# Will this change to a Trainium2 kernel pass its check?

The kernel runs 3 model parts in a row (gpt2xl, stablelm, starcoder3) on the 8 cores of one Trainium2 chip. It is written with Tile and Bass and kept as a source tree under src/, which a build step joins into one file. The check builds it, runs it in the instruction-level simulator with the race detector on, and compares the outputs with a reference. The source before the change passes.

## The change

~~~diff
--- a/src/gpt2xl/attention.py
+++ b/src/gpt2xl/attention.py
@@ -5,8 +5,7 @@
 from src.gpt2xl.config import DH, HEADS, HW
 BANK_KEYS = 512
 def head(core, h):
-    low, high = slice(0, DH), slice(DH, 2 * DH)
-    return ((core.sb("qk0")[low, :], core.sb("k0")[:]), (core.sb("qk0")[high, :], core.sb("k21")[high, :]), (core.sb("qk1")[low, :], core.sb("k21")[low, :]))[h]
+    return core.sb(f"q{h}"), core.sb("k01" if h < 2 else "k2")
 def scores(core, i, h, bank):
     nc, n = core.nc, (i + 1) * P
     q, k = head(core, h)
--- a/src/gpt2xl/head24.py
+++ b/src/gpt2xl/head24.py
@@ -2,7 +2,7 @@
 from src.common.cost import act, dve, product
 from src.common.softmax import weights
 from src.common.weave import On, Side, Take
-from src.gpt2xl.config import A, B, DH, KT, krows
+from src.gpt2xl.config import A, B, DH, KT
 BANK_KEYS = 512
 def project(core, c):
     nc, g, w, n = core.nc, core.vec["gh"], core.sb("w24"), c.own
@@ -14,17 +14,15 @@
     acc = core.ps(bank, [P, n])
     yield On("pe", KT * product(n))
     for k in range(KT):
-        r = krows(k)
-        nc.tensor.matmul(acc[:], lhsT=w[0:r, k, 0:P], rhs=own[0:r, k, :], start=k == 0, stop=k == KT - 1)
+        nc.tensor.matmul(acc[:], lhsT=w[:, k, 0:P], rhs=own[:, k, :], start=k == 0, stop=k == KT - 1)
     yield Side("dve", dve(n))
-    nc.vector.tensor_scalar(qk[:], acc[:], g.col("qk24"), core.sb("qscale")[:, 1:2], ALU.add, ALU.mult)
+    nc.vector.tensor_scalar(qk[:], acc[:], g.col("qk24"), core.sb("qscale")[:, 2:3], ALU.add, ALU.mult)
     core.give(bank)
     bank = yield Take("turn")
     acc = core.ps(bank, [n, DH])
     yield On("pe", KT * product(DH))
     for k in range(KT):
-        r = krows(k)
-        nc.tensor.matmul(acc[:], lhsT=own[0:r, k, :], rhs=w[0:r, k, P : P + DH], start=k == 0, stop=k == KT - 1)
+        nc.tensor.matmul(acc[:], lhsT=own[:, k, :], rhs=w[:, k, P : P + DH], start=k == 0, stop=k == KT - 1)
     yield On("dve", dve(DH))
     nc.vector.tensor_copy(out=v[:], in_=acc[:])
     core.give(bank)
@@ -60,7 +58,7 @@
     yield On("pe", len(blocks) * product(DH))
     for j, (x, r, _) in enumerate(blocks):
         nc.tensor.matmul(mix[:], lhsT=pt[0 : x.own, j, :], rhs=core.sb(f"v24_{x.name}")[:, r, :], start=j == 0, stop=j == len(blocks) - 1)
-    out, outT = core.sb(f"mix24_{c.name}", [n, DH]), core.sb(f"mix24T_{c.name}", [DH, n])
+    out, outT = core.sb(f"mix24_{c.name}", [n, DH]), core.sb(f"mix24T_{c.name}")
     yield On("dve", 150 + dve(DH))
     nc.vector.reciprocal(sm[:, 4:5], sm[:, 4:5])
     nc.vector.tensor_scalar(out[:], mix[:], sm[:, 4:5], None, ALU.mult)
@@ -70,6 +68,6 @@
     yield On("pe", product(P))
     nc.tensor.transpose(t[:], out[:], core.consts.ident[0:n, 0:n])
     yield On("dve", dve(n))
-    nc.vector.tensor_scalar(outT[:], t[:], g.col("v24", 0, DH), None, ALU.add)
+    nc.vector.tensor_scalar(outT[0:DH, :], t[:], g.col("v24", 0, DH), None, ALU.add)
     core.give(bank)
 
--- a/src/gpt2xl/loads.py
+++ b/src/gpt2xl/loads.py
@@ -23,7 +23,11 @@
     pool.memset(table[DH:P, 1::2], 1.0)
     pool.tensor_copy(out=core.sb("parity", [P, 1], F32)[:], in_=table[:, core.own("gpsimd", 1)])
 def clear(core):
-    core.nc.vector.memset(core.sb("wo", [P, KT, DP])[:, :, D:DP], 0.0)
+    wo = core.sb("wo", [P, KT, DP])
+    core.nc.vector.memset(wo[:, :, D:DP], 0.0)
+    core.nc.vector.memset(wo[DH:P, KT - 1, 0:D], 0.0)
+    for c in (A, B):
+        core.nc.vector.memset(core.sb(f"mix24T_{c.name}", [P, c.own])[DH:P, :], 0.0)
     for name in ("x_own", *(f"xn{i}" for i in range(4))):
         core.nc.gpsimd.memset(core.sb(name, [96 if name == "x_own" else P, DP])[:, D:DP], 0.0)
 def rows(core, tiles):
@@ -41,7 +45,7 @@
 def query_vectors(core):
     q, k = (given(core)[f"b_{n}"][core.own("scalar", HW)] for n in "qk")
     core.vec["gq"] = Vectors(core, "gq", [
-        ("qk0", 1, [(0, 0, q[0:P])]), ("qk1", 1, [(0, 0, q[P:HW]), (0, DH, k[0:DH])]), ("qk2", 1, [(0, 0, k[DH:HW])]),
+        ("qk0", 1, [(0, 0, q[0:P])]), ("qk1", 1, [(0, 0, k[0:P])]), ("qk2", 1, [(0, 0, q[P:HW]), (0, DH, k[P:HW])]),
     ], core.nc.scalar, core.nc.vector)
 def head_vectors(core):
     v = given(core)
@@ -56,12 +60,14 @@
     core.vec["g2"] = Vectors(core, "g2", [(n, FT if n == "b_up" else KT, split(v[n], P)) for n in ("g_m", "b_m", "b_up", "b_down")], core.nc.gpsimd)
 def queries_keys(core):
     nc, w = core.nc, core.sb("wqk", [P, KT, 2 * HW])
+    for t in (w, core.sb("wv", [P, KT, HW]), core.sb("w24", [P, KT, HW])):
+        nc.gpsimd.memset(t[LAST:P, KT - 1, :], 0.0)
     for i, n in enumerate("qk"):
         tiles_in(lambda out, in_: nc.sync.dma_start(out=out, in_=in_), w[:, :, i * HW : (i + 1) * HW], core.ins[f"{LAYER}w_{n}"][:, core.own("sync", HW)])
 def values(core):
-    tiles_in(lambda out, in_: core.nc.sync.dma_start(out=out, in_=in_), core.sb("wv", [P, KT, HW])[:], core.ins[LAYER + "w_v"][:, core.own("sync", HW)])
+    tiles_in(lambda out, in_: core.nc.sync.dma_start(out=out, in_=in_), core.sb("wv")[:], core.ins[LAYER + "w_v"][:, core.own("sync", HW)])
 def head24(core, n):
-    i, w24 = "qkv".index(n), core.sb("w24", [P, KT, HW])
+    i, w24 = "qkv".index(n), core.sb("w24")
     tiles_in(lambda out, in_: core.nc.sync.dma_start(out=out, in_=in_), w24[:, :, i * DH : (i + 1) * DH], core.ins[f"{LAYER}w_{n}"][:, HEADS * 8 * DH : D])
 def outputs(core):
     wo, src, quarter = core.sb("wo"), core.ins[LAYER + "w_o"], D // 4
@@ -75,9 +81,12 @@
     return core.stream.load(tile, [main, (tile[0:last, full, 0:cols], src[full * P : full * P + last, :])], urgent)
 def mlp(core):
     up = core.sb("wup", [P, KT, F])
+    core.nc.vector.memset(up[LAST:P, KT - 1, :], 0.0)
     return mlp_part(core, up, "w_up", KT - 1, F, LAST, True)
 def mlp_down(core):
     dn = core.sb("wdn", [P, FT, DP])
     core.nc.vector.memset(dn[:, :, D:DP], 0.0)
+    for rows in (slice(F % P, 2 * (F % P)), slice(2 * (F % P), P)):
+        core.nc.vector.memset(dn[rows, FT - 1, 0:D], 0.0)
     return mlp_part(core, dn, "w_down", FT - 1, D, F % P, False)
 
--- a/src/gpt2xl/mlp.py
+++ b/src/gpt2xl/mlp.py
@@ -3,7 +3,7 @@
 from src.common.gemm import gemm
 from src.common.norm import norm
 from src.common.weave import Either, Gap, On, Side, Wait
-from src.gpt2xl.config import A, B, EPS, FT, KT, LAST, frows, krows
+from src.gpt2xl.config import A, B, EPS, FLAST, FT, KT, LAST, frows
 from src.gpt2xl.qkv import tokens_of
 GELU_SET = "gelu_apprx_tanh_and_others"
 def norm2(core, c):
@@ -21,6 +21,9 @@
 def up(core, c, late):
     nc, g, h, w = core.nc, core.vec["g2"], tokens_of(core, "h2", c), core.sb("wup")
     hid = core.sb(f"hid_{c.name}", [P, FT, c.n])
+    yield On("dve", 400)
+    for rows in (slice(FLAST, 2 * FLAST), slice(2 * FLAST, P)):
+        nc.vector.memset(hid[rows, FT - 1, :], 0.0)
     def gelu(m, src):
         r = frows(m)
         core.use_table(GELU_SET)
@@ -33,7 +36,7 @@
             yield Side("act", act(c.n))
             gelu(m, ps)
         core.give(bank)
-    yield from gemm(core, c.banks, FT, KT, c.n, lambda m, k: w[0 : krows(k), k, m * P : m * P + frows(m)], lambda k: h[0 : krows(k), :, k, :], evacuate, frows)
+    yield from gemm(core, c.banks, FT, KT, c.n, lambda m, k: w[:, k, m * P : m * P + frows(m)], lambda k: h[:, :, k, :], evacuate, frows)
     if late:
         for i in B.tiles:
             yield Wait(f"soft{i}")
@@ -52,8 +55,8 @@
             core.copy(engine, to[:, :, m, :], ps.rearrange("p (s t) -> p s t", t=c.own))
             core.give(bank)
         def lhsT(m, k, first=first):
-            return w[0 : frows(k), k, (first + m) * P : (first + m + 1) * P]
-        yield from gemm(core, c.banks, last - first, FT, c.n, lhsT, lambda k: hid[0 : frows(k), k, :], evacuate)
+            return w[:, k, (first + m) * P : (first + m + 1) * P]
+        yield from gemm(core, c.banks, last - first, FT, c.n, lhsT, lambda k: hid[:, k, :], evacuate)
         core.weave.done[f"made{part}_{c.name}"] = core.weave.now
         yield Gap(dve(c.n))
         name = f"part{part}_{c.name}"
--- a/src/gpt2xl/oproj.py
+++ b/src/gpt2xl/oproj.py
@@ -1,13 +1,12 @@
 from src.common.core import ALU, BANK, F32, P
 from src.common.cost import dve, product
 from src.common.weave import On, Take
-from src.gpt2xl.config import DH, KT
+from src.gpt2xl.config import KT
 def passes(core, c):
     got = core.sb(f"got_{c.name}")[:].rearrange("p (r two) (j t) -> p r two j t", two=2, j=2)
     thirds = core.sb(f"thirds_{c.name}", [P, 4, c.own])
     core.nc.vector.tensor_tensor(thirds[:], got[:, :, 0, 1, :], got[:, :, 1, 1, :], ALU.add)
-    out = [(P, r, got[:, r // 2, r % 2, 0, :]) for r in range(8)] + [(P, 8 + r, thirds[:, r, :]) for r in range(4)]
-    return out + [(DH, 12, core.sb(f"mix24T_{c.name}")[:])]
+    return [*((r, got[:, r // 2, r % 2, 0, :]) for r in range(8)), *((8 + r, thirds[:, r, :]) for r in range(4)), (12, core.sb(f"mix24T_{c.name}")[:])]
 def project(core, c):
     nc, w, n = core.nc, core.sb("wo"), c.own
     x2, res = core.sb(f"x2_{c.name}", [P, KT, n], F32), core.sb("xres")
@@ -16,11 +15,11 @@
     for first in range(0, KT, each):
         bank = yield Take(c.banks)
         open_sums.append((range(first, min(KT, first + each)), bank, core.ps(bank, [P, each, n])))
-    for i, (rows, tile, mix) in enumerate(todo):
+    for i, (tile, mix) in enumerate(todo):
         for tiles, _, acc in open_sums:
             yield On("pe", len(tiles) * product(n))
             for m in tiles:
-                lhsT = w[0:rows, tile, m * P : (m + 1) * P]
+                lhsT = w[:, tile, m * P : (m + 1) * P]
                 nc.tensor.matmul(acc[:, m - tiles[0], :], lhsT=lhsT, rhs=mix, start=not i and m == tiles[0], stop=i == len(todo) - 1, skip_group_check=True)
     for tiles, bank, acc in open_sums:
         at = slice(tiles[0], tiles[-1] + 1)
--- a/src/gpt2xl/plan.py
+++ b/src/gpt2xl/plan.py
@@ -6,7 +6,7 @@
     "wo": (KT * DP * 2, "start", "o_b"), "wup": (KT * F * 2, "ld_mlp", "up_b"), "wdn": (FT * DP * 2, "ld_mlp", "down_b"),
     "x_own": (DP * 2, "start", "own"), "xres": (KT * 96 * 4, "own", "o_b"),
     "h1_a": (KT * A.n * 2, "ln1", "a_in"), "h1_b": (KT * B.n * 2, "ln1_b", "b_in"),
-    "qk0": (T * 2, "qkv_a", "attn_b"), "qk1": (T * 2, "qkv_a", "attn_b"), "qk2": (T * 2, "qkv_a", "attn_b"), "k0": (T * 2, "qkv_a", "attn_b"), "k21": (T * 2, "qkv_a", "attn_b"),
+    "q0": (T * 2, "start", "attn_b"), "q1": (T * 2, "start", "attn_b"), "q2": (T * 2, "start", "attn_b"), "k01": (T * 2, "qkv_a", "attn_b"), "k2": (T * 2, "qkv_a", "attn_b"),
     "v": (6 * HW * 2, "qkv_a", "attn_b"),
     "gap": ((7 * B.own + B.n) * 4, "start", "attn_a"), "parities": (32, "start", "attn_a"),
     "k24_a": (A.n * 2, "start", "mix24_b"), "v24_a": (8 * 64 * 2, "start", "mix24_b"), "k24_b": (B.n * 2, "start", "mix24_b"), "v24_b": (8 * 64 * 2, "start", "mix24_b"),
@@ -32,7 +32,7 @@
         f"h1own_{n}": (own, f"h24_{n}", f"h24_{n}"), f"qk24_{n}": (2 * c.own, f"h24_{n}", f"mix24_{n}"), f"v24o_{n}": (128, f"h24_{n}", f"mix24_{n}"),
         f"mask24_{n}": (2 * c.n, "start", f"mix24_{n}"), f"p24_{n}": (2 * (c.first + c.n), f"mix24_{n}", f"mix24_{n}"),
         f"pt24_{n}": (16 * c.own * 2, f"mix24_{n}", f"mix24_{n}"), f"sm24_{n}": (32, f"mix24_{n}", f"mix24_{n}"), f"mix24_{n}": (128, f"mix24_{n}", f"mix24_{n}"),
-        f"mix24T_{n}": (2 * c.own, f"mix24_{n}", f"o_{n}"), f"mixT_{n}": (2 * c.n * 2, f"attn_{n}", f"o_{n}"),
+        f"mix24T_{n}": (2 * c.own, "start", f"o_{n}"), f"mixT_{n}": (2 * c.n * 2, f"attn_{n}", f"o_{n}"),
         f"x2_{n}": (2 * own, f"o_{n}", f"down_{n}"), f"thirds_{n}": (4 * c.own * 2, f"o_{n}", f"o_{n}"), f"c_{n}": (2 * own, norm, norm), f"sq_{n}": (2 * own, norm, norm),
         f"st_{n}": (3 * c.own * 4, norm, norm), f"h2own_{n}": (own, norm, f"up_{n}"),
         f"hid_{n}": (FT * c.n * 2, f"up_{n}", f"down_{n}"), 
--- a/src/gpt2xl/qkv.py
+++ b/src/gpt2xl/qkv.py
@@ -1,46 +1,55 @@
 from src.common.core import ACT, ALU, F32, P
 from src.common.cost import act, copies, dve, product
-from src.common.gemm import gemm
+from src.common.gemm import BURST
 from src.common.weave import Either, On, Take
-from src.gpt2xl.config import DH, HW, KT, SCALE, T, krows
+from src.gpt2xl.config import DH, HW, KT, SCALE, T
 def tokens_of(core, name, c):
     return core.sb(f"{name}_{c.name}")[:].rearrange("p r (k t) -> p r k t", t=c.own)
+LOW, HIGH, ALL = slice(0, DH), slice(DH, P), slice(0, P)
 def first_scales(core):
     s = core.sb("qscale", [P, 6], F32)
-    core.nc.vector.memset(s[:, 0:2], SCALE)
-    core.nc.vector.memset(s[DH:P, 1:2], 1.0)
-    core.nc.vector.memset(s[:, 2:3], 1.0)
+    for rows, m, scale in ((ALL, 0, SCALE), (ALL, 1, 1.0), (LOW, 2, SCALE), (HIGH, 2, 1.0)):
+        core.nc.vector.memset(s[rows, m : m + 1], scale)
+    for h, zeros in enumerate((HIGH, LOW, HIGH)):
+        core.nc.vector.memset(core.sb(f"q{h}", [P, T])[zeros, :], 0.0)
 def scales(core):
     s = core.sb("qscale")
     yield On("dve", 200)
     core.nc.vector.tensor_tensor(s[:, 3:6], core.vec["gq"].cols[:, 0:3], s[:, 0:3], ALU.mult)
-def read(core, engine, m, out, ps):
+def read(core, engine, m, rows, out, ps):
     s = core.sb("qscale")
+    bias, scale = s[rows, 3 + m : 4 + m], s[rows, m : m + 1]
     if engine == "act":
-        core.nc.scalar.activation(out, ps, ACT.Identity, bias=s[:, 3 + m : 4 + m], scale=s[:, m : m + 1])
+        core.nc.scalar.activation(out, ps, ACT.Identity, bias=bias, scale=scale)
     else:
-        core.nc.vector.tensor_scalar(out, ps, s[:, m : m + 1], s[:, 3 + m : 4 + m], ALU.mult, ALU.add)
+        core.nc.vector.tensor_scalar(out, ps, scale, bias, ALU.mult, ALU.add)
 def queries_keys(core, c, tiles):
     nc, g, w, h, first, n = core.nc, core.vec["gq"], core.sb("wqk"), core.sb(f"h1_{c.name}"), tiles[0] * P, len(tiles) * P
-    dst = [core.sb(f"qk{m}", [P, T]) for m in range(3)]
-    at, own = slice(first, first + n), slice(first - c.first, first - c.first + n)
-    def evacuate(m, ps, bank):
+    k01, k2 = core.sb("k01", [P, T]), core.sb("k2", [P, T])
+    at, own, each = slice(first, first + n), slice(first - c.first, first - c.first + n), max(1, int(BURST / product(n)))
+    for m, parts in enumerate((((ALL, 0, P),), ((ALL, HW, P),), ((LOW, P, DH), (HIGH, HW + P, DH)))):
+        bank = yield Take(c.banks)
+        acc = core.ps(bank, [P, n])
+        for start in range(0, KT, each):
+            last = min(KT, start + each)
+            yield On("pe", (last - start) * product(n))
+            for k in range(start, last):
+                for rows, col, wide in parts:
+                    nc.tensor.matmul(acc[rows, :], lhsT=w[:, k, col : col + wide], rhs=h[:, k, own], start=k == 0, stop=k == KT - 1)
         if g.cols is None:
             yield from g.turn()
             yield from scales(core)
-        engine = yield Either({"dve": dve(n), "act": act(n) + 90}, side=m < 2)
-        read(core, engine, m, dst[m][:, at], ps)
+        for rows, out in (((LOW, core.sb("q0")), (HIGH, core.sb("q1"))), ((ALL, k01),), ((HIGH, k2), (LOW, core.sb("q2"))))[m]:
+            engine = yield Either({"dve": dve(n), "act": act(n) + 90}, side=m < 2)
+            read(core, engine, m, rows, out[rows, at], acc[rows, :])
         core.give(bank)
-    yield from gemm(core, c.banks, 3, KT, n, lambda m, k: w[0 : krows(k), k, m * P : (m + 1) * P], lambda k: h[0 : krows(k), k, own], evacuate)
-    k0, swapped = core.sb("k0", [DH, T]), core.sb("k21", [P, T])
-    for out, lhsT, rhs in ((k0, core.consts.ident[DH:P, DH:P], dst[1][DH:P, at]), (swapped, core.consts.swap[:], dst[2][:, at])):
-        bank = yield Take(c.banks)
-        ps = core.ps(bank, [P, n])[0 : out.shape[0], :]
-        yield On("pe", product(n))
-        nc.tensor.matmul(ps, lhsT=lhsT, rhs=rhs, start=True, stop=True)
-        engine = yield Either(copies(n, half=False))
-        core.copy(engine, out[:, at], ps)
-        core.give(bank)
+    bank = yield Take(c.banks)
+    ps = core.ps(bank, [P, n])[LOW, :]
+    yield On("pe", product(n) + 200)
+    nc.tensor.matmul(ps, lhsT=core.consts.ident[HIGH, HIGH], rhs=k2[HIGH, at], start=True, stop=True)
+    engine = yield Either(copies(n, half=False))
+    core.copy(engine, k2[LOW, at], ps)
+    core.give(bank)
 def values(core, c, tiles):
     nc, w, v, h = core.nc, core.sb("wv"), core.sb("v", [P, 6, HW]), core.sb(f"h1_{c.name}")
     for i in tiles:
@@ -48,8 +57,7 @@
         acc = core.ps(bank, [P, HW])
         yield On("pe", KT * product(HW))
         for k in range(KT):
-            r = krows(k)
-            nc.tensor.matmul(acc[:], lhsT=h[0:r, k, at : at + P], rhs=w[0:r, k, :], start=k == 0, stop=k == KT - 1)
+            nc.tensor.matmul(acc[:], lhsT=h[:, k, at : at + P], rhs=w[:, k, :], start=k == 0, stop=k == KT - 1)
         engine = yield Either(copies(HW, half=False))
         core.copy(engine, v[:, i, :], acc[:])
         core.give(bank)
--- a/src/stablelm/loads.py
+++ b/src/stablelm/loads.py
@@ -11,6 +11,7 @@
         yield from core.stream.load(w, [(w[:], core.ins[LAYER + key][:, :].rearrange("(k p) c -> p k c", p=P))])
 def down(core):
     w, src, full = core.sb("s_wd", [P, FT, D]), core.ins[LAYER + "w_down"], FT - 1
+    core.nc.gpsimd.memset(w[FLAST:P, full, :], 0.0)
     main = w[:, 0:full, :], src[0 : full * P, :].rearrange("(k p) c -> p k c", p=P)
     return core.stream.load(w, [main, (w[0:FLAST, full, :], src[full * P : F, :])])
 
--- a/src/stablelm/mlp.py
+++ b/src/stablelm/mlp.py
@@ -2,7 +2,7 @@
 from src.common.cost import act, dve, product
 from src.common.sections import Sections
 from src.common.weave import Gap, On, Side, Take
-from src.stablelm.config import FT, KT, OWN, OWNERS, PARTS, SUMS, TOKENS, frows
+from src.stablelm.config import FLAST, FT, KT, OWN, OWNERS, PARTS, SUMS, TOKENS, frows
 TANH_SETS = ("gelu_apprx_tanh_and_others", "exp_and_others")
 BLOCK = 4
 def gate_up(core):
@@ -10,6 +10,7 @@
     tmp = [core.sb(f"s_t{i}", [P, TOKENS], F32) for i in range(2)]
     if core.table not in TANH_SETS:
         core.use_table(TANH_SETS[0])
+    core.nc.gpsimd.memset(hid[FLAST:P, FT - 1, :], 0.0)
     sections = Sections(core, "gate_up", 4)
     for m in range(FT):
         banks = (yield Take("pairs")), (yield Take("pairs"))
@@ -68,7 +69,7 @@
         for i, acc in enumerate(banks):
             cols = slice((m + i) * P, (m + i + 1) * P)
             for k in range(FT):
-                mm = nc.tensor.matmul(acc[:], lhsT=w[0 : frows(k), k, cols], rhs=hid[0 : frows(k), k, :], start=k == 0, stop=k == FT - 1)
+                mm = nc.tensor.matmul(acc[:], lhsT=w[:, k, cols], rhs=hid[:, k, :], start=k == 0, stop=k == FT - 1)
             mm.then_inc(made, 1)
             engine, src = (nc.scalar if i % 2 else nc.vector), acc[:].rearrange("p (s t) -> p s t", t=OWN)
             engine.wait_ge(made, i + 1)
--- a/src/starcoder3/attention.py
+++ b/src/starcoder3/attention.py
@@ -40,13 +40,14 @@
     nc.vector.tensor_scalar(p, p, sm[:, 1:2], None, ALU.mult)
     yield from turn(core, p, pT)
     bank, v, vn = (yield Take("gemm")), core.sb("c_v"), core.sb("c_vn")
-    mix = core.ps(bank, [P, PAIRS, GROUP])
+    mix, rows = core.ps(bank, [P, PAIRS, GROUP]), [slice(i * GROUP, (i + 1) * GROUP) for i in range(PAIRS)]
     for i in range(PAIRS):
-        rows = slice(i * GROUP, (i + 1) * GROUP)
-        yield On("pe", (BLOCKS + 1) * product(GROUP))
+        yield On("pe", BLOCKS * product(GROUP))
         for b in range(BLOCKS):
-            nc.tensor.matmul(mix[:, i, :], lhsT=v[:, i, b * P : (b + 1) * P], rhs=pT[:, b, rows], start=b == 0, stop=False)
-        nc.tensor.matmul(mix[:, i, :], lhsT=vn[:, i, :], rhs=pT[0:1, BLOCKS, rows], start=False, stop=True)
+            nc.tensor.matmul(mix[:, i, :], lhsT=v[:, i, b * P : (b + 1) * P], rhs=pT[:, b, rows[i]], start=not i and not b, stop=False, skip_group_check=True)
+    yield On("pe", PAIRS * product(GROUP) + 200)
+    for i in range(PAIRS):
+        nc.tensor.matmul(mix[:, i, :], lhsT=vn[:, i, :], rhs=pT[0:1, BLOCKS, rows[i]], start=False, stop=i == PAIRS - 1, skip_group_check=True)
     out = core.sb("c_mix", [P, KV, GROUP, SEQS])
     yield On("dve", 400)
     for b in range(SEQS):
~~~

## Review

The change widens matmuls in src/gpt2xl to full 128 rows and relies on zeroed tails in weights, hid and mix24T, and on new tiles q0, q1, q2, k01, k2. Question: which files does src/ hold, and how large is the tree to follow?

~~~text
$ wc -l src/*
    1 src/NAME
  206 src/build.py
   50 src/common/arena.py
   22 src/common/consts.py
   39 src/common/core.py
   14 src/common/cost.py
   45 src/common/exchange.py
   15 src/common/gemm.py
   45 src/common/norm.py
    7 src/common/sections.py
   20 src/common/softmax.py
   35 src/common/stream.py
   22 src/common/turn.py
   39 src/common/vectors.py
   19 src/common/warm.py
  123 src/common/weave.py
   85 src/gpt2xl/attention.py
   21 src/gpt2xl/config.py
   74 src/gpt2xl/head24.py
   82 src/gpt2xl/loads.py
   66 src/gpt2xl/mlp.py
   75 src/gpt2xl/norm1.py
   29 src/gpt2xl/oproj.py
   29 src/gpt2xl/output.py
   40 src/gpt2xl/plan.py
   56 src/gpt2xl/qkv.py
   32 src/links.py
   12 src/main.py
  185 src/schedule.py
    8 src/stablelm/config.py
   15 src/stablelm/loads.py
   77 src/stablelm/mlp.py
   34 src/stablelm/norm.py
   22 src/stablelm/output.py
   12 src/stablelm/plan.py
   55 src/starcoder3/attention.py
   11 src/starcoder3/config.py
   15 src/starcoder3/keys.py
   23 src/starcoder3/loads.py
   20 src/starcoder3/norm.py
   29 src/starcoder3/output.py
   15 src/starcoder3/plan.py
   62 src/starcoder3/qkv.py
 1886 total
~~~

Question: how does src/gpt2xl/plan.py state the sections over which each tile lives, and which tiles carry a start from the first section?

~~~text
$ cat -n src/gpt2xl/plan.py | sed -n '1,80p'
1	from src.gpt2xl.config import A, B, DP, F, FT, HW, KT, T
2	BUFFERS = {
3	    "g1_rows": (256, "start", "ln1"), "g1": (4 * 26, "ln1", "ln1_b"), "gq_rows": (256, "start", "qkv_a"), "gq": (12, "qkv_a", "qkv_a"), "gh_rows": (256, "start", "h24_a"), "gh": (4 * 17, "h24_a", "b_in"),
4	    "g2_rows": (256, "start", "o_a"), "g2": (4 * 46, "o_a", "down_b"), "qscale": (24, "start", "qkv_b"), "parity": (4, "start", "attn_b"),
5	    "wqk": (KT * 2 * HW * 2, "start", "qkv_b"), "wv": (KT * HW * 2, "start", "qkv_b"), "w24": (KT * HW * 2, "start", "h24_b"),
6	    "wo": (KT * DP * 2, "start", "o_b"), "wup": (KT * F * 2, "ld_mlp", "up_b"), "wdn": (FT * DP * 2, "ld_mlp", "down_b"),
7	    "x_own": (DP * 2, "start", "own"), "xres": (KT * 96 * 4, "own", "o_b"),
8	    "h1_a": (KT * A.n * 2, "ln1", "a_in"), "h1_b": (KT * B.n * 2, "ln1_b", "b_in"),
9	    "qk0": (T * 2, "qkv_a", "attn_b"), "qk1": (T * 2, "qkv_a", "attn_b"), "qk2": (T * 2, "qkv_a", "attn_b"), "k0": (T * 2, "qkv_a", "attn_b"), "k21": (T * 2, "qkv_a", "attn_b"),
10	    "v": (6 * HW * 2, "qkv_a", "attn_b"),
11	    "gap": ((7 * B.own + B.n) * 4, "start", "attn_a"), "parities": (32, "start", "attn_a"),
12	    "k24_a": (A.n * 2, "start", "mix24_b"), "v24_a": (8 * 64 * 2, "start", "mix24_b"), "k24_b": (B.n * 2, "start", "mix24_b"), "v24_b": (8 * 64 * 2, "start", "mix24_b"),
13	    "got_a": (8 * 2 * A.own * 2, "start", "o_a"), "got_b": (8 * 2 * B.own * 2, "start", "o_b"),
14	    "h2_a": (KT * A.n * 2, "start", "up_a"), 
15	    "h2_b": (KT * B.n * 2, "link2", "up_b"), 
16	}
17	for i in range(6):
18	    norm = "ln1" if i < 2 else "ln1_b"
19	    BUFFERS |= {f"x{i}": (DP * 2, "start", norm)}
20	    if i < 4:
21	        BUFFERS |= {f"xn{i}": (DP * 2, "start", "both"), f"ln1_st{i}": (5 * 6 * 4, "start", "both")}
22	for i in range(3):
23	    BUFFERS |= {f"p{i}": (T * 2, "attn_a", "attn_b"), f"pt{i}": (8 * 128 * 2, "attn_a", "attn_b"), f"sm{i}": (32, "attn_a", "attn_b"), f"mix{i}": (2 * 128 * 2, "attn_a", "attn_b")}
24	for c in (A, B):
25	    for part, (first, last) in enumerate(c.parts):
26	        size = (last - first) * c.n * 2
27	        BUFFERS |= {f"part{part}_{c.name}": (size, f"down_{c.name}", f"down_{c.name}"), f"slots{part}_{c.name}": (size, "link2" if c is A else "link4", f"down_{c.name}")}
28	        BUFFERS[f"rows{part}_{c.name}"] = ((last - first) * 256, "rows_a" if c is A else "down_b", f"rows_{c.name}")
29	    n = c.name
30	    own, norm = KT * c.own * 2, "n_b" if c is B else "o_a"
31	    BUFFERS |= {
32	        f"h1own_{n}": (own, f"h24_{n}", f"h24_{n}"), f"qk24_{n}": (2 * c.own, f"h24_{n}", f"mix24_{n}"), f"v24o_{n}": (128, f"h24_{n}", f"mix24_{n}"),
33	        f"mask24_{n}": (2 * c.n, "start", f"mix24_{n}"), f"p24_{n}": (2 * (c.first + c.n), f"mix24_{n}", f"mix24_{n}"),
34	        f"pt24_{n}": (16 * c.own * 2, f"mix24_{n}", f"mix24_{n}"), f"sm24_{n}": (32, f"mix24_{n}", f"mix24_{n}"), f"mix24_{n}": (128, f"mix24_{n}", f"mix24_{n}"),
35	        f"mix24T_{n}": (2 * c.own, f"mix24_{n}", f"o_{n}"), f"mixT_{n}": (2 * c.n * 2, f"attn_{n}", f"o_{n}"),
36	        f"x2_{n}": (2 * own, f"o_{n}", f"down_{n}"), f"thirds_{n}": (4 * c.own * 2, f"o_{n}", f"o_{n}"), f"c_{n}": (2 * own, norm, norm), f"sq_{n}": (2 * own, norm, norm),
37	        f"st_{n}": (3 * c.own * 4, norm, norm), f"h2own_{n}": (own, norm, f"up_{n}"),
38	        f"hid_{n}": (FT * c.n * 2, f"up_{n}", f"down_{n}"), 
39	        f"y0T_{n}": (own, f"down_{n}", f"rows_{n}"),
40	    }
~~~

The tree has 43 files. The printed plan.py has no q0 to q2 and gives mix24T from mix24_a or mix24_b; the diff gives q0 to q2 and mix24T from the section start. Question: what are D, DP, LAST, FLAST, KT, FT, HW and the group sizes in src/gpt2xl/config.py?

~~~text
$ cat -n src/gpt2xl/config.py | sed -n '1,21p'
1	T, D, KT, LAST = 768, 1600, 13, 64
2	DP = KT * 128
3	HEADS, DH = 3, 64
4	HW = HEADS * DH
5	F, FT, FLAST = 800, 7, 32
6	EPS = 1e-05
7	SCALE = 0.125
8	OWN = 96
9	class Chunk:
10	    def __init__(self, name, first, n, parts):
11	        self.name, self.first, self.n, self.own = name, first, n, n // 8
12	        self.parts = parts
13	        self.banks = "gemm_b" if first else "gemm"
14	        self.tiles = range(first // 128, (first + n) // 128)
15	        self.at = 0 if first else 64
16	        self.banks_at = 0 if first else 512
17	A, B = Chunk("a", 0, 256, ((0, 8), (8, KT))), Chunk("b", 256, 512, ((0, 5), (5, 10), (10, KT)))
18	def frows(m):
19	    return FLAST if m == FT - 1 else 128
20	def krows(k):
21	    return LAST if k == KT - 1 else 128
~~~

config.py gives D 1600, KT 13, LAST 64, F 800, FT 7, FLAST 32, and a chunk A of 256 and B of 512. Question: how does norm1.py build h1, and what does it leave in rows 64 to 127 of tile 12?

~~~text
$ cat -n src/gpt2xl/norm1.py | sed -n '1,75p'
1	from src.common.core import ACT, ALU, BF16, F32, P
2	from src.common.cost import act, dve, dve_fast, product
3	from src.common.norm import rstd
4	from src.common.turn import turn_blocks
5	from src.common.weave import Either, Gap, On, Take, Wait
6	from src.gpt2xl.config import B, D, DP, EPS, KT, OWN
7	STATS = 400
8	def statistics_on_dve(core, x, st):
9	    nc, n = core.nc, D // STATS
10	    yield On("dve", n * 480 + 200)
11	    for j in range(n):
12	        nc.vector.bn_stats(out=st[:, j, :], in_=x[:, j * STATS : (j + 1) * STATS])
13	    mv = st[:, n, 0:2]
14	    nc.vector.bn_aggr(out=mv, in_=st[:, 0:n, :])
15	    yield On("act", 500)
16	    rstd(core, st[:, n, 2:3], mv[:, 1:2], 1.0, EPS)
17	    return mv[:, 0:1], st[:, n, 2:3]
18	def statistics_on_act(core, x, st, work):
19	    nc, total, less, square, scale = core.nc, *(st[:, 0, i : i + 1] for i in range(4))
20	    yield On("act", act(D) + 200)
21	    nc.scalar.activation(work, x, ACT.Identity, scale=1.0, accum_out=total)
22	    nc.scalar.mul(less, total, -1.0 / D)
23	    yield On("act", act(D) + 500)
24	    nc.scalar.activation(work, x, ACT.Square, bias=less, scale=1.0, accum_out=square)
25	    rstd(core, scale, square, 1.0 / D, EPS)
26	    return less, scale
27	def arrival(i):
28	    return (0.0, 0.0, 6500.0, 8000.0, 18500.0, 22000.0)[i]
29	def normalise(core, i, on_act, turn):
30	    nc, x = core.nc, core.sb(f"x{i}")[:, 0:D]
31	    st, xn = core.sb(f"ln1_st{turn}", [P, D // STATS + 1, 6], F32), core.sb(f"xn{turn}", [P, DP])
32	    yield Gap(max(0.0, arrival(i) - core.weave.now))
33	    mean, scale = yield from statistics_on_act(core, x, st, xn[:, 0:D]) if on_act else statistics_on_dve(core, x, st)
34	    yield On("dve", dve_fast(D))
35	    nc.vector.tensor_scalar(xn[:, 0:D], x, mean, scale, ALU.add if on_act else ALU.subtract, ALU.mult)
36	    core.weave.done[f"xn{i}"] = core.weave.now
37	def turn_pair(core, c, pair, turn):
38	    nc, g, h = core.nc, core.vec["g1"], core.sb(f"h1_{c.name}", [P, KT, c.n])
39	    at = slice((pair[0] - c.tiles[0]) * P, (pair[1] + 1 - c.tiles[0]) * P)
40	    yield from g.turn()
41	    for first in range(0, KT, 4):
42	        bank, tiles = (yield Take("four")), range(first, min(KT, first + 4))
43	        ps = core.ps(bank, [P, 4, 2 * P], BF16)
44	        yield On("pe", 2 * len(tiles) * product(P))
45	        for k in tiles:
46	            for j in range(2):
47	                nc.tensor.transpose(ps[:, k - first, j * P : (j + 1) * P], core.sb(f"xn{turn + j}")[:, k * P : (k + 1) * P], core.consts.ident[:])
48	        engine = yield Either({"act": len(tiles) * act(2 * P), "dve": len(tiles) * dve(2 * P)})
49	        for k in tiles:
50	            if engine == "act":
51	                nc.scalar.activation(h[:, k, at], ps[:, k - first, :], ACT.Identity, bias=g.col("b_a", k), scale=g.col("g_a", k))
52	            else:
53	                nc.vector.tensor_scalar(h[:, k, at], ps[:, k - first, :], g.col("g_a", k), g.col("b_a", k), ALU.mult, ALU.add)
54	        core.give(bank)
55	def norm1(core, c, on_act):
56	    w, under_way = core.weave, []
57	    for i in range(0, len(c.tiles), 2):
58	        pair, slot = (c.tiles[i], c.tiles[i + 1]), (yield Take("xn"))
59	        under_way.append((pair, slot, 2 * slot[0][1]))
60	        for j, t in enumerate(pair):
61	            w.spawn(f"norm{t}", w.within(w.current, normalise(core, t, t in on_act, 2 * slot[0][1] + j)), before="b" if c is B else "main")
62	    for pair, slot, turn in under_way:
63	        for t in pair:
64	            yield Wait(f"xn{t}")
65	        yield from turn_pair(core, c, pair, turn)
66	        core.give(slot)
67	        w.done[f"turned{pair[1]}"] = w.now
68	    yield Gap(400)
69	def residual(core):
70	    nc, g, x, res = core.nc, core.vec["gh"], core.sb("x_own"), core.sb("xres", [P, KT, OWN], F32)
71	    yield from g.turn()
72	    def evacuate(first, n, ps):
73	        yield On("dve", dve(n * OWN))
74	        nc.vector.tensor_tensor(res[:, first : first + n, :], ps, g.wide("b_o", n, first, OWN), ALU.add)
75	    yield from turn_blocks(core, "turn", KT, lambda k: x[:, k * P : (k + 1) * P], OWN, P, evacuate)
~~~

norm1.py writes h1 on all 128 rows of each tile k through g_a and b_a columns (lines 49 to 53), so tile 12 rows 64 to 127 take padding of xn and of the vectors. Question: how does src/common/vectors.py fill the unused rows of its columns?

~~~text
$ cat -n src/common/vectors.py | sed -n '1,39p'
1	from src.common.core import BF16, F32, P
2	from src.common.cost import dve_half, product
3	from src.common.weave import On, Take
4	class Vectors:
5	    def __init__(self, core, name, layout, queue, clear=None):
6	        self.core, self.name, self.at, self.cols = core, name, {}, None
7	        self.count = sum(n for _, n, _ in layout)
8	        self.raw = raw = core.sb(name + "_rows", [P, P], BF16)
9	        (clear or core.nc.gpsimd).memset(raw[:], 0.0)
10	        row = 0
11	        for key, n, parts in layout:
12	            self.at[key] = row
13	            for first, col, src in parts:
14	                src = src if len(src.shape) == 2 else src.unsqueeze(0)
15	                queue.dma_start(out=raw[row + first : row + first + src.shape[0], col : col + src.shape[1]], in_=src)
16	            row += n
17	    def turn(self):
18	        if self.cols is not None:
19	            return
20	        bank = yield Take("turn")
21	        turned = self.core.ps(bank, [P, P], BF16)
22	        yield On("pe", product(P))
23	        self.core.nc.tensor.transpose(turned[:, 0:P], self.raw[:], self.core.consts.ident[:])
24	        self.cols = self.core.sb(self.name, [P, self.count], F32)
25	        yield On("dve", dve_half(self.count))
26	        self.core.nc.vector.tensor_copy(out=self.cols[:], in_=turned[:, 0 : self.count])
27	        self.core.give(bank)
28	    def col(self, key, i=0, rows=P, base=0):
29	        at = self.at[key] + i
30	        return self.cols[base : base + rows, at : at + 1]
31	    def wide(self, key, n, first, reps):
32	        at = self.at[key] + first
33	        return self.cols[:, at : at + n].unsqueeze(2).to_broadcast([P, n, reps])
34	def split(v, tiles):
35	    n, full = v.shape[0], v.shape[0] // P
36	    parts = [(0, 0, v[0 : full * P].rearrange("(k p) -> k p", p=P))] if full else []
37	    if n % P:
38	        parts.append((full, 0, v[full * P : n]))
39	    return parts
~~~

config.py and norm1.py leave the vector tails to vectors.py. Question: in src/gpt2xl/loads.py, which padding columns do the memsets zero?

~~~text
$ cat -n src/gpt2xl/loads.py | sed -n '1,80p'
1	import concourse.bass as bass
2	from src.common.consts import MASKED
3	from src.common.core import ALU, F32, P
4	from src.common.vectors import Vectors, split
5	from src.gpt2xl.config import A, B, D, DH, DP, F, FT, HEADS, HW, KT, LAST, T
6	LAYER = "gpt2xl_"
7	def tiles_in(start, dst, src, full=KT - 1, last=LAST):
8	    if full:
9	        start(dst[:, 0:full, :], src[0 : full * P, :].rearrange("(k p) c -> p k c", p=P))
10	    if last:
11	        start(dst[0:last, full, :], src[full * P : full * P + last, :])
12	def masks(core):
13	    pool, most = core.nc.gpsimd, B.own * 7
14	    gap = core.sb("gap", [B.own, most + B.n], F32)
15	    pool.iota(gap[:], [[1, most + B.n]], base=-most, channel_multiplier=-1, allow_small_or_imprecise_dtypes=True)
16	    for c in (A, B):
17	        start = core.number("gpsimd") * -c.own + most
18	        pool.tensor_scalar(core.sb(f"mask24_{c.name}", [c.own, c.n])[:], gap[0 : c.own, bass.ds(start, c.n)], 0.0, MASKED, ALU.is_gt, ALU.mult)
19	def parity(core):
20	    pool, table = core.nc.gpsimd, core.sb("parities", [P, 8], F32)
21	    pool.memset(table[:], 0.0)
22	    pool.memset(table[0:DH, 0::2], 1.0)
23	    pool.memset(table[DH:P, 1::2], 1.0)
24	    pool.tensor_copy(out=core.sb("parity", [P, 1], F32)[:], in_=table[:, core.own("gpsimd", 1)])
25	def clear(core):
26	    core.nc.vector.memset(core.sb("wo", [P, KT, DP])[:, :, D:DP], 0.0)
27	    for name in ("x_own", *(f"xn{i}" for i in range(4))):
28	        core.nc.gpsimd.memset(core.sb(name, [96 if name == "x_own" else P, DP])[:, D:DP], 0.0)
29	def rows(core, tiles):
30	    for i in tiles:
31	        core.nc.sync.dma_start(out=core.sb(f"x{i}", [P, DP])[:, 0:D], in_=core.ins[LAYER + "x"][i * P : (i + 1) * P, :])
32	def own_rows(core):
33	    x = core.sb("x_own")
34	    for c in (B, A):
35	        core.nc.sync.dma_start(out=x[c.at : c.at + c.own, 0:D], in_=core.ins[LAYER + "x"][core.own("sync", c.own, c.first), :])
36	def given(core):
37	    return {k[len(LAYER):]: a for k, a in core.ins.items() if k.startswith(LAYER)}
38	def first_vectors(core):
39	    v = given(core)
40	    core.vec["g1"] = Vectors(core, "g1", [(n, KT, split(v[n], P)) for n in ("g_a", "b_a")], core.nc.gpsimd, core.nc.vector)
41	def query_vectors(core):
42	    q, k = (given(core)[f"b_{n}"][core.own("scalar", HW)] for n in "qk")
43	    core.vec["gq"] = Vectors(core, "gq", [
44	        ("qk0", 1, [(0, 0, q[0:P])]), ("qk1", 1, [(0, 0, q[P:HW]), (0, DH, k[0:DH])]), ("qk2", 1, [(0, 0, k[DH:HW])]),
45	    ], core.nc.scalar, core.nc.vector)
46	def head_vectors(core):
47	    v = given(core)
48	    val = v["b_v"][core.own("gpsimd", HW)]
49	    shared = {n: v[f"b_{n}"][HEADS * 8 * DH : D] for n in "qkv"}
50	    core.vec["gh"] = Vectors(core, "gh", [
51	        ("qk24", 1, [(0, 0, shared["q"]), (0, DH, shared["k"])]),
52	        ("v", 2, split(val, P) + [(1, DH, val[P:HW])]), ("v24", 1, [(0, 0, shared["v"])]), ("b_o", KT, split(v["b_o"], P)),
53	    ], core.nc.gpsimd, core.nc.vector)
54	def mlp_vectors(core):
55	    v = given(core)
56	    core.vec["g2"] = Vectors(core, "g2", [(n, FT if n == "b_up" else KT, split(v[n], P)) for n in ("g_m", "b_m", "b_up", "b_down")], core.nc.gpsimd)
57	def queries_keys(core):
58	    nc, w = core.nc, core.sb("wqk", [P, KT, 2 * HW])
59	    for i, n in enumerate("qk"):
60	        tiles_in(lambda out, in_: nc.sync.dma_start(out=out, in_=in_), w[:, :, i * HW : (i + 1) * HW], core.ins[f"{LAYER}w_{n}"][:, core.own("sync", HW)])
61	def values(core):
62	    tiles_in(lambda out, in_: core.nc.sync.dma_start(out=out, in_=in_), core.sb("wv", [P, KT, HW])[:], core.ins[LAYER + "w_v"][:, core.own("sync", HW)])
63	def head24(core, n):
64	    i, w24 = "qkv".index(n), core.sb("w24", [P, KT, HW])
65	    tiles_in(lambda out, in_: core.nc.sync.dma_start(out=out, in_=in_), w24[:, :, i * DH : (i + 1) * DH], core.ins[f"{LAYER}w_{n}"][:, HEADS * 8 * DH : D])
66	def outputs(core):
67	    wo, src, quarter = core.sb("wo"), core.ins[LAYER + "w_o"], D // 4
68	    heads = src[0 : 8 * HW, :].rearrange("(r x) c -> x r c", x=HW)
69	    columns = [slice(first, first + quarter) for first in range(0, D, quarter)]
70	    thirds = [(wo[odd * DH : (odd + 1) * DH, 8:12, at], heads[P:HW, odd::2, at]) for at in columns for odd in range(2)]
71	    return core.stream.load(wo, [(wo[:, 0:8, 0:D], heads[0:P, :, :]), *thirds, (wo[0:DH, 12, 0:D], src[8 * HW : D, :])], urgent=True)
72	def mlp_part(core, tile, key, full, cols, last, urgent):
73	    src = core.ins[LAYER + key]
74	    main = tile[:, 0:full, 0:cols], src[0 : full * P, :].rearrange("(k p) c -> p k c", p=P)
75	    return core.stream.load(tile, [main, (tile[0:last, full, 0:cols], src[full * P : full * P + last, :])], urgent)
76	def mlp(core):
77	    up = core.sb("wup", [P, KT, F])
78	    return mlp_part(core, up, "w_up", KT - 1, F, LAST, True)
79	def mlp_down(core):
80	    dn = core.sb("wdn", [P, FT, DP])
~~~

vectors.py clears all 128 rows of raw before its loads, so the g_a and b_a columns are zero past D, and loads.py zeroes the xn padding columns, which makes h1 rows 64 to 127 of tile 12 finite. Question: how does arena.py place and free tiles?

~~~text
$ cat -n src/common/arena.py | sed -n '1,50p'
1	from src.common.core import BF16
2	LIMIT = 207 * 1024
3	ALIGN = 32
4	TURNS = 60
5	def size_of(dtype):
6	    return 2 if dtype == BF16 else 4
7	def place(wanted, free, order):
8	    offset, placed = {}, []
9	    for name, (size, born, dies) in sorted(wanted.items(), key=lambda kv: (order(*kv[1]), kv[0])):
10	        at = 0
11	        for lo, hi in sorted((o, o + s) for o, s, b, d in placed if not (free(d, born) or free(dies, b))):
12	            if at + size <= lo:
13	                break
14	            at = max(at, hi)
15	        offset[name] = at
16	        placed.append((at, size, born, dies))
17	    return offset, max(o + s for o, s, _, _ in placed)
18	class Arena:
19	    def __init__(self, pool, steps, buffers):
20	        self.pool, self.buffers = pool, buffers
21	        past = {}
22	        def look(step):
23	            if step not in past:
24	                past[step] = set(steps[step]).union(*(look(p) for p in steps[step]))
25	            return past[step]
26	        for step in steps:
27	            look(step)
28	        self.free = free = lambda dies, born: dies in past[born]
29	        count = {s: len(p) for s, p in past.items()}
30	        self.wanted = wanted = {n: (-(-size // ALIGN) * ALIGN, born, dies) for n, (size, born, dies) in buffers.items()}
31	        for turn in range(TURNS):
32	            order = lambda size, born, dies: -size * (1 + turn % 5 / 8 * (count[dies] - count[born]) + (size * (turn + 7) // 32) % 11 * turn / 99)
33	            self.offset, self.top = place(wanted, free, order)
34	            if self.top <= LIMIT:
35	                break
36	        assert self.top <= LIMIT, f"SBUF: {self.top} bytes wanted, {LIMIT} there"
37	    def before(self, step):
38	        born = [(self.offset[n], self.wanted[n][0]) for n, b in self.buffers.items() if b[1] == step]
39	        needs = set()
40	        for n, (size, _, dies) in self.wanted.items():
41	            at = self.offset[n]
42	            if self.free(dies, step) and any(at < o + s and o < at + size for o, s in born):
43	                needs.add(dies)
44	        return needs
45	    def tile(self, name, shape, dtype):
46	        size = size_of(dtype)
47	        for n in shape[1:]:
48	            size *= n
49	        assert size <= self.buffers[name][0], f"{name} needs {size} bytes, the plan has {self.buffers[name][0]}"
50	        return self.pool.tile(list(shape), dtype, name=name, offset=self.offset[name])
~~~

Question: which docs lines say what start does to a PSUM bank, per partition or for the whole bank?

~~~text
$ grep -rnE 'start=|start flag|accumulat' docs
(library or docs, not printed)
~~~

The docs search pointed to docs/trainium-docs/memories/02-psum.md lines 13, 14, 105 to 124: on TRN2 a start flag clears the has_written bits, not the data, of the whole 2 KiB bank, in just the 32-partition quadrants that the matmul writes. Question: how does 02-psum.md treat two open groups in one bank on different rows?

~~~text
$ cat -n docs/trainium-docs/memories/02-psum.md | sed -n '103,165p'
(library or docs, not printed)
~~~

Question: how does src/gpt2xl/head24.py fill h1own on tile 12, and what ranges do qk24 and mix24T take?

~~~text
$ cat -n src/gpt2xl/head24.py | sed -n '1,74p'
1	from src.common.core import ALU, BF16, F32, P
2	from src.common.cost import act, dve, product
3	from src.common.softmax import weights
4	from src.common.weave import On, Side, Take
5	from src.gpt2xl.config import A, B, DH, KT, krows
6	BANK_KEYS = 512
7	def project(core, c):
8	    nc, g, w, n = core.nc, core.vec["gh"], core.sb("w24"), c.own
9	    yield from g.turn()
10	    own = core.sb(f"h1own_{c.name}", [P, KT, n])
11	    yield On("act", act(KT * n))
12	    nc.scalar.copy(own[:], core.sb(f"h1_{c.name}")[:, :, core.own("scalar", n)])
13	    qk, v, bank = core.sb(f"qk24_{c.name}", [P, n]), core.sb(f"v24o_{c.name}", [n, DH]), (yield Take("turn"))
14	    acc = core.ps(bank, [P, n])
15	    yield On("pe", KT * product(n))
16	    for k in range(KT):
17	        r = krows(k)
18	        nc.tensor.matmul(acc[:], lhsT=w[0:r, k, 0:P], rhs=own[0:r, k, :], start=k == 0, stop=k == KT - 1)
19	    yield Side("dve", dve(n))
20	    nc.vector.tensor_scalar(qk[:], acc[:], g.col("qk24"), core.sb("qscale")[:, 1:2], ALU.add, ALU.mult)
21	    core.give(bank)
22	    bank = yield Take("turn")
23	    acc = core.ps(bank, [n, DH])
24	    yield On("pe", KT * product(DH))
25	    for k in range(KT):
26	        r = krows(k)
27	        nc.tensor.matmul(acc[:], lhsT=own[0:r, k, :], rhs=w[0:r, k, P : P + DH], start=k == 0, stop=k == KT - 1)
28	    yield On("dve", dve(DH))
29	    nc.vector.tensor_copy(out=v[:], in_=acc[:])
30	    core.give(bank)
31	    yield from core.link.gather(core.sb(f"k24_{c.name}")[:], qk[DH:P, :], more=True)
32	    yield from core.link.gather(core.sb(f"v24_{c.name}")[:], v[:])
33	def attend(core, c):
34	    nc, g, n, m = core.nc, core.vec["gh"], c.own, core.sb(f"mask24_{c.name}")
35	    chunks, q, keys = [x for x in (A, B) if x.first <= c.first], core.sb(f"qk24_{c.name}"), c.first + c.n
36	    bank = yield Take("score2")
37	    s = core.ps(bank, [n, 2 * BANK_KEYS])
38	    yield On("pe", 2 * product(keys))
39	    for x in chunks:
40	        at = slice(x.banks_at, x.banks_at + x.n)
41	        nc.tensor.matmul(s[:, at], lhsT=q[0:DH, :], rhs=core.sb(f"k24_{x.name}")[:].rearrange("p r t -> p (r t)"), start=True, stop=x is not c)
42	        if x is c:
43	            nc.tensor.matmul(s[:, at], lhsT=core.consts.ident[0:n, 0:n], rhs=m[:], start=False, stop=True)
44	    first = c.banks_at if c is A else B.banks_at
45	    p, pt, sm = core.sb(f"p24_{c.name}", [n, keys]), core.sb(f"pt24_{c.name}", [P, 16, n]), core.sb(f"sm24_{c.name}", [n, 8], F32)
46	    yield from weights(core, s[:, first : first + keys], keys, p[:], sm[:, 0:1], sm[:, 4:5])
47	    core.give(bank)
48	    blocks = [(x, r, x.banks_at - first + r * x.own) for x in chunks for r in range(8)]
49	    bank = yield Take("turn")
50	    t = core.ps(bank, [P, 16, n], BF16)
51	    yield On("pe", len(blocks) * product(n))
52	    for j, (x, r, col) in enumerate(blocks):
53	        nc.tensor.transpose(t[0 : x.own, j, :], p[:, col : col + x.own], core.consts.ident[0:n, 0:n])
54	    for i, x in enumerate(chunks):
55	        yield On("dve", dve(8 * n))
56	        nc.vector.tensor_copy(out=pt[0 : x.own, i * 8 : i * 8 + 8, :], in_=t[0 : x.own, i * 8 : i * 8 + 8, :])
57	    core.give(bank)
58	    bank = yield Take("turn")
59	    mix = core.ps(bank, [n, DH])
60	    yield On("pe", len(blocks) * product(DH))
61	    for j, (x, r, _) in enumerate(blocks):
62	        nc.tensor.matmul(mix[:], lhsT=pt[0 : x.own, j, :], rhs=core.sb(f"v24_{x.name}")[:, r, :], start=j == 0, stop=j == len(blocks) - 1)
63	    out, outT = core.sb(f"mix24_{c.name}", [n, DH]), core.sb(f"mix24T_{c.name}", [DH, n])
64	    yield On("dve", 150 + dve(DH))
65	    nc.vector.reciprocal(sm[:, 4:5], sm[:, 4:5])
66	    nc.vector.tensor_scalar(out[:], mix[:], sm[:, 4:5], None, ALU.mult)
67	    core.give(bank)
68	    bank = yield Take("turn")
69	    t = core.ps(bank, [DH, n], BF16)
70	    yield On("pe", product(P))
71	    nc.tensor.transpose(t[:], out[:], core.consts.ident[0:n, 0:n])
72	    yield On("dve", dve(n))
73	    nc.vector.tensor_scalar(outT[:], t[:], g.col("v24", 0, DH), None, ALU.add)
74	    core.give(bank)
~~~

Question: does src/common/norm.py write all 128 rows of its output, tile 12 included?

~~~text
$ cat -n src/common/norm.py | sed -n '1,45p'
1	from src.common.core import ACT, ALU, AXIS, P
2	from src.common.cost import act, dve
3	from src.common.weave import On, Side, Take
4	ROOT_SET = "natural_log_exp_and_others"
5	def rstd(core, out, var, scale, eps):
6	    nc = core.nc
7	    rows = var.shape[0]
8	    core.use_table(ROOT_SET)
9	    nc.scalar.activation(out, var, ACT.Ln, bias=core.consts.eps(eps)[0:rows, :], scale=scale)
10	    nc.scalar.activation(out, out, ACT.Exp, scale=-0.5)
11	def sum_tiles(core, x, work):
12	    core.nc.vector.tensor_reduce(work, x.rearrange("p k t -> p t k"), AXIS.X, ALU.add)
13	def sum_partitions(core, bank, n, work):
14	    out = core.ps(bank, [P, n])
15	    core.nc.tensor.matmul(out[:], lhsT=core.consts.ones[:], rhs=work, start=True, stop=True)
16	    return out
17	def norm(core, x, c, sq, st, kt, last, n, eps, gain, bias, out, shape=lambda ap: ap):
18	    nc, width, once = core.nc, (kt - 1) * P + last, dve(kt * n)
19	    wide = lambda ap: ap.unsqueeze(1).to_broadcast([P, kt, n])
20	    yield On("dve", once)
21	    sum_tiles(core, x, st[:, 0, :])
22	    bank = yield Take("turn")
23	    yield On("pe", 500)
24	    total = sum_partitions(core, bank, n, st[:, 0, :])
25	    yield On("dve", once)
26	    nc.vector.scalar_tensor_tensor(c, wide(total[:]), -1.0 / width, x, ALU.mult, ALU.add)
27	    if last < P:
28	        nc.vector.memset(c[last:P, kt - 1, :], 0.0)
29	    core.give(bank)
30	    yield On("act", act(kt * n))
31	    nc.scalar.activation(sq, c, ACT.Square, scale=1.0)
32	    yield On("dve", once)
33	    sum_tiles(core, sq, st[:, 1, :])
34	    yield Side("dve", once)
35	    nc.vector.tensor_tensor(c, c, gain, ALU.mult)
36	    bank = yield Take("turn")
37	    yield On("pe", 500)
38	    total = sum_partitions(core, bank, n, st[:, 1, :])
39	    yield On("act", 2 * act(n))
40	    rstd(core, st[:, 2, :], total[:], 1.0 / width, eps)
41	    core.give(bank)
42	    yield On("dve", once)
43	    nc.vector.tensor_tensor(c, c, wide(st[:, 2, :]), ALU.mult)
44	    yield On("dve", once)
45	    nc.vector.tensor_tensor(out, shape(c), shape(bias), ALU.add)
~~~

02-psum.md treats accumulation groups that share a bank but no quadrant as independent; norm.py writes zero tails before the gain, and head24.py copies all h1 rows. Question: what do the further lines of 02-psum.md say of skip_group_check?

~~~text
$ cat -n docs/trainium-docs/memories/02-psum.md | sed -n '166,200p'
(library or docs, not printed)
~~~

02-psum.md line 169 says skipped matmuls open no group. Still open is the arena packing. Question: what does the check report?

## Verdict

1. The change runs products over 128 rows with zeroed tails, pads queries with zeros (q0 to q2 against k01 and k2), and groups the starcoder3 sums.
2. Before, krows and frows kept unwritten rows out. Now memsets in loads.py, mlp.py and stablelm do. Tile 12 of h1 is written on all rows (norm1.py 47 to 53, vectors.py 9), h1own copies it (head24.py 12), and norm.py 27 to 45 writes all rows of h2own.
3. Head 0 reads its query on rows 0 to 63, head 1 on 64 to 127, head 2 on 0 to 63; the other rows are zero. The key halves and the vector layout match, and k2 rows 0 to 63 come from the identity product.
4. LOW and HIGH groups lie in different quadrants, which 02-psum.md 127, 156 and 169 allow.
5. In starcoder3 one start clears the bits of the whole bank, the first product into each later column range overwrites, and skipped matmuls open no group (02-psum.md 166, 169).
6. Memory is open: q0 to q2 and mix24T now live from start, and arena.py 31 to 36 tries up to 60 orders under 207 KiB. The five 1536-byte tiles remain five, so the packing likely fits. This risk weighs most, and the outcome is likely a pass.

Forecast: passes.

## The check

~~~text
tile_stack_gpt2xl_stablelm_starcoder3.py: 41 modules, 1741 lines
Relative error of output 0 in the simulator: 3.917e-03
Relative error of output 1 in the simulator: 5.489e-03
Relative error of output 2 in the simulator: 6.168e-03
1 passed
~~~

## What the pass rests on

The check passed with relative errors of 3.917e-03, 5.489e-03 and 6.168e-03, so the packing fitted and the run raised nothing. The diff shows that scores now multiply all 128 rows of a query tile of which the projection writes 64. Question: what does the check report when just the zeroing of those other rows is taken away?

The memset in first_scales of src/gpt2xl/qkv.py writes the 64 rows of q0, q1 and q2 that the projection does not write. It guards the scores products, which contract over all 128 rows and whose key rows in k01 hold the keys of another head. Without it, the matmul in scores should read rows of q0 that nothing has written through that tile, and the simulator should stop there with its message on an uninitialized read.

~~~diff
--- a/src/gpt2xl/qkv.py
+++ b/src/gpt2xl/qkv.py
@@ -11,7 +11,7 @@
     for rows, m, scale in ((ALL, 0, SCALE), (ALL, 1, 1.0), (LOW, 2, SCALE), (HIGH, 2, 1.0)):
         core.nc.vector.memset(s[rows, m : m + 1], scale)
     for h, zeros in enumerate((HIGH, LOW, HIGH)):
-        core.nc.vector.memset(core.sb(f"q{h}", [P, T])[zeros, :], 0.0)
+        core.sb(f"q{h}", [P, T])
 def scales(core):
     s = core.sb("qscale")
     yield On("dve", 200)
~~~

Bad read: the build likely succeeds, and the simulator stops at a scores matmul in src/gpt2xl/attention.py that reads uninitialized rows of a query tile, likely rows 64 to 127 of q0.

~~~text
tile_stack_gpt2xl_stablelm_starcoder3.py: 41 modules, 1741 lines
E   concourse.bass_interp.WorkerFailure: Worker process crashed during simulation: 1 (exit code 1), 2 (exit code 1), 3 (exit code 1), 4 (exit code 1), 5 (exit code 1), 6 (exit code 1), 7 (exit code 1), 8 (exit code 1)
E   Worker 1 raised RuntimeError: Attempt to read data for sbuf tensor q0_182 (id: 18) accessed memory that's partially uninitialized [len(self.mem_ids) = 174]
E   caused by RuntimeError: in instruction I-4586: OpDebugInfo(OpDebugInfoData { op_name: None, tensorizer_id: None, filename: Some("tile_stack_gpt2xl_stablelm_starcoder3.py"), lineno: Some(640), bass_funcname: Some("gpt2xl_attention__scores"), kernel_name: Some("test_tile_stack_gpt2xl_stablelm_starcoder3:timed_kernel"), 
E   (The other workers' errors are in this exception's `raised`, and on stderr.)
1 failed
~~~

## Why

The changed kernel passed. In src/gpt2xl/qkv.py the projection writes 64 rows each of q0, q1 and q2, and first_scales zeroes the other 64, so scores in src/gpt2xl/attention.py multiplies over 128 written rows; for heads 0 and 1 the other head's keys in k01 meet zeros. With that memset removed and the allocation kept, the run failed in gpt2xl_attention__scores on a partially uninitialized read of q0. No run tried another value than zero. Nor do the runs isolate the zeroed tails of the weights, hid and mix24T, the shared PSUM tile in queries_keys, the single start in src/starcoder3/attention.py, or the memory placement. In these runs, scores held where each query row it multiplied had been written, and failed where rows of q0 had not.

Read before the verdict: src/gpt2xl/plan.py:1-80, src/gpt2xl/config.py:1-21, src/gpt2xl/norm1.py:1-75, src/common/vectors.py:1-39, src/gpt2xl/loads.py:1-80, src/common/arena.py:1-50, docs/trainium-docs/memories/02-psum.md:103-165, src/gpt2xl/head24.py:1-74, src/common/norm.py:1-45, docs/trainium-docs/memories/02-psum.md:166-200.
